# Will this change to a Trainium2 kernel pass its check?

The kernel runs 3 model parts in a row (beit, dsv2, gptneo) on the 8 cores of one Trainium2 chip. It is written with Tile and Bass and kept as a source tree under src/, which a build step joins into one file. The check builds it, runs it in the instruction-level simulator with the race detector on, and compares the outputs with a reference. The source before the change passes.

## The change

~~~diff
--- a/src/common/stream.py
+++ b/src/common/stream.py
@@ -1,8 +1,8 @@
 from typing import NamedTuple
 from src.common.order import after
-RING = 70
+RING = 40
 PIECE = 1024
-BYTES, SMALL = 1 << 19, 1 << 16
+BYTES = 1 << 19
 LIMIT = {"w2": 3 << 19, "w4": 3 << 19, "w5": 3 << 20, "w6": 3 << 20}
 class Load(NamedTuple):
     buf: str
@@ -42,25 +42,24 @@
         if not loads:
             return
         groups = {}
-        for i, p in enumerate(p for load in loads for p in cut(load, self.env.sb[load.buf])):
-            groups.setdefault((p.buf, i if p.bytes > SMALL else None), []).append(p)
+        for p in (p for load in loads for p in cut(load, self.env.sb[load.buf])):
+            groups.setdefault(p.buf, []).append(p)
         assert len(groups) <= RING, f"{stage}: {len(groups)} groups"
-        sems = {key: self.sems[(self.turn + i) % RING] for i, key in enumerate(groups)}
+        sems = {buf: self.sems[(self.turn + i) % RING] for i, buf in enumerate(groups)}
         self.turn += len(groups)
-        done = {(sems[key], 16 * len(pieces)): [self.env.sb[key[0]][:]] for key, pieces in groups.items()}
+        done = {(sems[buf], 16 * len(pieces)): [self.env.sb[buf][:]] for buf, pieces in groups.items()}
         with self.env.tc.tile_critical(name=f"stream_{stage.replace('.', '_')}", done=done) as section:
             self._start(groups, sems, LIMIT.get(stage))
         if gate is not None:
             after(self.env.tc, section, gate)
     def _start(self, groups, sems, limit):
         nc, flying = self.env.nc, []
-        for key, pieces in groups.items():
-            size = sum(p.bytes for p in pieces)
-            while flying and limit and sum(s for s, _, _ in flying) + size > limit:
-                _, sem, value = flying.pop(0)
-                nc.sync.wait_ge(sem, value)
-            for p in pieces:
-                getattr(nc, p.queue).dma_start(p.dst, p.src).then_inc(sems[key], 16)
-            if pieces[0].queue == "sync":
-                flying.append((size, sems[key], 16 * len(pieces)))
+        for buf, pieces in groups.items():
+            for i, p in enumerate(pieces):
+                while flying and limit and sum(f[0] for f in flying) + p.bytes > limit:
+                    _, sem, value = flying.pop(0)
+                    nc.sync.wait_ge(sem, value)
+                getattr(nc, p.queue).dma_start(p.dst, p.src).then_inc(sems[buf], 16)
+                if p.queue == "sync":
+                    flying.append((p.bytes, sems[buf], 16 * (i + 1)))
 
--- a/src/gptneo/plan.py
+++ b/src/gptneo/plan.py
@@ -33,9 +33,9 @@
     blocks = lambda ap: ap.rearrange("(j p) n -> p j n", p=128)
     cache = lambda ap: ap.rearrange("b h r e -> r b h e")
     out = [load._replace(at="w4") for load in vectors.loads("neo", VECTORS, ins)]
-    out += [Load("neo.k_past", whole, cache(ins["gptneo_k_past"][:, :, :, :]), "scalar", "w6")]
+    out += [Load("neo.k_past", whole, cache(ins["gptneo_k_past"][:, :, :, :]), at="w6")]
     out += [Load(f"neo.w_{n}", whole, blocks(ins[f"gptneo_w_{n}"][:, :]), at="w6") for n in "qkv"]
-    out.append(Load("neo.v_past", whole, cache(ins["gptneo_v_past"][:, :, :, :]), "scalar", "w6"))
+    out.append(Load("neo.v_past", whole, cache(ins["gptneo_v_past"][:, :, :, :]), at="w6"))
     out.append(Load("neo.w_o", whole, blocks(ins["gptneo_w_o"][:, :]), at="w6"))
     for c in range(4):
         quarter = ins["gptneo_b_o"][c * QUARTER : (c + 1) * QUARTER]
--- a/src/schedule.py
+++ b/src/schedule.py
@@ -93,6 +93,7 @@
     env.phase("dsv2.experts")
     rows = [dsv2_finish.rows(env, a) for a in range(3)]
     env.stream.issue("w5", env.marks["dsv2.h2T_all0"])
+    env.stream.issue("w6")
     run_all(U(0, range(0, 1)))
     steps(N[2])
     barrier()
@@ -107,7 +108,6 @@
     run_all(U(0, range(6, 7)), D(0))
     dsv2_experts.send(env, 0)
     barrier()
-    env.stream.issue("w6", env.marks["dsv2_up0.last"])
     run_all(U(2, range(0, 5)), first)
     barrier()
     run_all(U(2, range(5, 7)), D(2))
~~~

## Review

The diff regroups the streamed loads by buffer, shrinks RING from 70 to 40 and lets partial counts of one semaphore gate the queue. Starting from its hunk in src/common/stream.py: how are pieces cut, which queue does each get, and where are the ring semaphores allocated?

~~~text
$ cat -n src/common/stream.py | sed -n '1,70p'
1	from typing import NamedTuple
2	from src.common.order import after
3	RING = 70
4	PIECE = 1024
5	BYTES, SMALL = 1 << 19, 1 << 16
6	LIMIT = {"w2": 3 << 19, "w4": 3 << 19, "w5": 3 << 20, "w6": 3 << 20}
7	class Load(NamedTuple):
8	    buf: str
9	    dst: object
10	    src: object
11	    queue: str = "sync"
12	    at: str = ""
13	class Piece(NamedTuple):
14	    buf: str
15	    dst: object
16	    src: object
17	    queue: str
18	    bytes: int
19	def cut(load, tile):
20	    dst, n = load.dst(tile), load.src.shape[-1]
21	    k = next(k for k in range(min(n, PIECE), 0, -1) if n % k == 0)
22	    out = []
23	    for c in range(0, n, k):
24	        to, of = dst[..., c : c + k], load.src[..., c : c + k]
25	        rows = max(1, BYTES // (256 * k)) if len(to.shape) == 3 else 1
26	        for j in range(0, to.shape[1], rows) if len(to.shape) == 3 else (None,):
27	            part = slice(j, min(j + rows, to.shape[1])) if j is not None else None
28	            cut_to, cut_of = (to, of) if part is None else (to[:, part], of[:, part])
29	            size = 2
30	            for s in cut_to.shape:
31	                size *= s
32	            out.append(Piece(load.buf, cut_to, cut_of, load.queue, size))
33	    return out
34	class Stream:
35	    def __init__(self, env, loads):
36	        self.env, self.waiting, self.turn = env, {}, 0
37	        self.sems = [env.tc.alloc_semaphore(f"stream{i}") for i in range(RING)]
38	        for load in loads:
39	            self.waiting.setdefault(load.at or env.sb.bufs[load.buf].first, []).append(load)
40	    def issue(self, stage, gate=None):
41	        loads = self.waiting.pop(stage, ())
42	        if not loads:
43	            return
44	        groups = {}
45	        for i, p in enumerate(p for load in loads for p in cut(load, self.env.sb[load.buf])):
46	            groups.setdefault((p.buf, i if p.bytes > SMALL else None), []).append(p)
47	        assert len(groups) <= RING, f"{stage}: {len(groups)} groups"
48	        sems = {key: self.sems[(self.turn + i) % RING] for i, key in enumerate(groups)}
49	        self.turn += len(groups)
50	        done = {(sems[key], 16 * len(pieces)): [self.env.sb[key[0]][:]] for key, pieces in groups.items()}
51	        with self.env.tc.tile_critical(name=f"stream_{stage.replace('.', '_')}", done=done) as section:
52	            self._start(groups, sems, LIMIT.get(stage))
53	        if gate is not None:
54	            after(self.env.tc, section, gate)
55	    def _start(self, groups, sems, limit):
56	        nc, flying = self.env.nc, []
57	        for key, pieces in groups.items():
58	            size = sum(p.bytes for p in pieces)
59	            while flying and limit and sum(s for s, _, _ in flying) + size > limit:
60	                _, sem, value = flying.pop(0)
61	                nc.sync.wait_ge(sem, value)
62	            for p in pieces:
63	                getattr(nc, p.queue).dma_start(p.dst, p.src).then_inc(sems[key], 16)
64	            if pieces[0].queue == "sync":
65	                flying.append((size, sems[key], 16 * len(pieces)))
~~~

Lines 57 to 65 of src/common/stream.py wait today only for a group's full count, while the diff waits for 16*(i+1) of a buffer whose later pieces may already be started; allocation is at line 37. What do the docs say about semaphore increments of several transfers and their order?

~~~text
$ grep -rnE '[Ss]emaphore.*(race|order|partial|increment)|(race|FIFO|in order|out of order).*([Ss]emaphore|DMA|queue)|(DMA|queue).*(FIFO|in order|out of order)' docs
(library or docs, not printed)
~~~

The diff changes the waits in src/common/stream.py to partial waits, and moves w6 in src/schedule.py to before U(0). Which lines of src issue streams, and which buffers are placed for w6 or take k_past, v_past and the w_ names?

~~~text
$ grep -rnE 'stream\.issue|w6|neo\.(k_past|v_past|w_)|\"w5\"' src
src/gptneo/project.py:5:    mix, w = sb["neo.mixT"], sb["neo.w_o"]
src/gptneo/plan.py:8:    Buf("neo.k_past", (B, HEADS, DH), BF, "dsv2.experts", "neo.attention"),
src/gptneo/plan.py:10:    *(Buf(f"neo.w_{n}", (KT, HEADS * DH), BF, "dsv2.experts", "neo.attention") for n in "qkv"),
src/gptneo/plan.py:11:    Buf("neo.v_past", (B, HEADS, DH), BF, "dsv2.experts", "neo.attention"),
src/gptneo/plan.py:12:    Buf("neo.w_o", (HEADS, D), BF, "dsv2.experts", "neo.attention"),
src/gptneo/plan.py:36:    out += [Load("neo.k_past", whole, cache(ins["gptneo_k_past"][:, :, :, :]), "scalar", "w6")]
src/gptneo/plan.py:37:    out += [Load(f"neo.w_{n}", whole, blocks(ins[f"gptneo_w_{n}"][:, :]), at="w6") for n in "qkv"]
src/gptneo/plan.py:38:    out.append(Load("neo.v_past", whole, cache(ins["gptneo_v_past"][:, :, :, :]), "scalar", "w6"))
src/gptneo/plan.py:39:    out.append(Load("neo.w_o", whole, blocks(ins["gptneo_w_o"][:, :]), at="w6"))
src/gptneo/attention.py:30:        nc.tensor.matmul(mix[:, i : i + 1], lhsT=sb["neo.v_past"][:, b, h, :], rhs=sb["neo.pT"][:, i : i + 1], start=True, stop=True)
src/gptneo/cache.py:5:    src, out = env.sb["neo.k_past"], env.sb["neo.kT"]
src/gptneo/qkv.py:10:            accumulate(nc, ps[:, i, h * B : (h + 1) * B], [(sb[f"neo.w_{n}"][:, j, cols], sb["neo.hT"][:, j, :]) for j in range(KT)])
src/schedule.py:37:    env.stream.issue("s1")
src/schedule.py:39:    env.stream.issue("s2")
src/schedule.py:40:    env.stream.issue("small")
src/schedule.py:45:        env.stream.issue("s3")
src/schedule.py:63:        env.stream.issue("w2", env.marks["beit.up1"])
src/schedule.py:81:    env.stream.issue("w4", env.marks["dsv2.lift"])
src/schedule.py:95:    env.stream.issue("w5", env.marks["dsv2.h2T_all0"])
src/schedule.py:110:    env.stream.issue("w6", env.marks["dsv2_up0.last"])
src/common/stream.py:6:LIMIT = {"w2": 3 << 19, "w4": 3 << 19, "w5": 3 << 20, "w6": 3 << 20}
src/common/env.py:12:        self.stream.issue(name, gate)
src/dsv2/plan.py:71:    late = {"at": "w5"}
~~~

The docs grep pointed to docs/trainium-docs/engines/05-dma-engines.md line 147: the engines of a DMA finish independently. The src grep lists the stages, and w6 places w_q, w_k, w_v, both past caches and w_o, the tensors first placed at dsv2.experts (src/gptneo/plan.py lines 8 to 12). Can increments of several transfers on one semaphore meet a partial count?

~~~text
$ cat -n docs/trainium-docs/engines/05-dma-engines.md | sed -n '129,185p'
(library or docs, not printed)
~~~

The docs grep at docs/trainium-docs/programming-models/02-tile.md line 157 told of an increment that waits for the previous section's count on a listed semaphore. For the partial waits of the diff: which library lines detect a semaphore race or an unordered increment?

~~~text
$ grep -rnE '[Ss]emaphore.?[Rr]ace|different increments|other increments|unordered.*(inc|sem)|ambiguous|partial.*(wait|count)|wait.*partial' lib/concourse
(library or docs, not printed)
~~~

Lines 147 and 152 of the DMA page showed that two transfers in flight on one semaphore can jointly reach a partial count. The library grep pointed to the SemaphoreRace class at line 42 of lib/concourse/race_detector.pyi. Does the file say for which waits and increments the simulator raises that class?

~~~text
$ cat -n lib/concourse/race_detector.pyi | sed -n '1,70p'
(library or docs, not printed)
~~~

The src grep showed that src/gptneo/plan.py places the w6 tensors at dsv2.experts and that lines 36 to 39 load them. Following the diff hunk in that file: which shapes do these tensors have?

~~~text
$ cat -n src/gptneo/plan.py | sed -n '1,48p'
1	from src.common import vectors
2	from src.common.arena import Buf
3	from src.common.stream import Load
4	from src.common.types import BF, F32
5	from src.gptneo.config import B, D, DH, HEADS, KT, PAIRS, PAST, QUARTER, VECTORS
6	BUFS = [
7	    *vectors.bufs("neo", VECTORS, "neo.attention", "dsv2.attention"),
8	    Buf("neo.k_past", (B, HEADS, DH), BF, "dsv2.experts", "neo.attention"),
9	    Buf("neo.kT", (HEADS, B, PAST), BF, "neo.attention", "neo.attention"),
10	    *(Buf(f"neo.w_{n}", (KT, HEADS * DH), BF, "dsv2.experts", "neo.attention") for n in "qkv"),
11	    Buf("neo.v_past", (B, HEADS, DH), BF, "dsv2.experts", "neo.attention"),
12	    Buf("neo.w_o", (HEADS, D), BF, "dsv2.experts", "neo.attention"),
13	    Buf("neo.b_o", (QUARTER,), BF, "dsv2.attention", "end"),
14	    Buf("neo.hT", (KT, B), BF, "neo.cache", "neo.attention"),
15	    Buf("neo.q", (PAIRS,), BF, "neo.attention", "neo.attention"),
16	    Buf("neo.kv", (2, PAIRS), F32, "neo.attention", "neo.attention"),
17	    Buf("neo.qk", (PAIRS,), F32, "neo.attention", "neo.attention"),
18	    Buf("neo.s", (PAIRS,), F32, "neo.attention", "neo.attention"),
19	    Buf("neo.p", (PAST + 1,), F32, "neo.attention", "neo.attention", PAIRS),
20	    Buf("neo.p_new", (PAIRS,), BF, "neo.attention", "neo.attention", PAIRS),
21	    Buf("neo.pT", (PAIRS,), BF, "neo.attention", "neo.attention"),
22	    Buf("neo.new", (PAIRS,), F32, "neo.attention", "neo.attention"),
23	    Buf("neo.mixT", (PAIRS,), BF, "neo.attention", "neo.attention"),
24	    Buf("neo.part", (D,), BF, "neo.attention", "end", B),
25	    Buf("neo.base", (QUARTER,), F32, "neo.attention", "end"),
26	    Buf("neo.y", (QUARTER,), BF, "neo.attention", "end"),
27	    Buf("neo.parts", (D,), BF, "dsv2.attention", "end"),
28	]
29	LANDING = ("neo.parts",)
30	def loads(env):
31	    ins = env.ins
32	    whole = lambda tile: tile[:]
33	    blocks = lambda ap: ap.rearrange("(j p) n -> p j n", p=128)
34	    cache = lambda ap: ap.rearrange("b h r e -> r b h e")
35	    out = [load._replace(at="w4") for load in vectors.loads("neo", VECTORS, ins)]
36	    out += [Load("neo.k_past", whole, cache(ins["gptneo_k_past"][:, :, :, :]), "scalar", "w6")]
37	    out += [Load(f"neo.w_{n}", whole, blocks(ins[f"gptneo_w_{n}"][:, :]), at="w6") for n in "qkv"]
38	    out.append(Load("neo.v_past", whole, cache(ins["gptneo_v_past"][:, :, :, :]), "scalar", "w6"))
39	    out.append(Load("neo.w_o", whole, blocks(ins["gptneo_w_o"][:, :]), at="w6"))
40	    for c in range(4):
41	        quarter = ins["gptneo_b_o"][c * QUARTER : (c + 1) * QUARTER]
42	        out.append(Load("neo.b_o", lambda tile, c=c: tile[32 * c : 32 * c + B], quarter.partition_broadcast(B), at="w4"))
43	    return out
~~~

The src grep showed stream.issue at lines 63, 81, 95 and 110 of src/schedule.py, with the w6 gate on dsv2_up0.last at line 110. Following the schedule hunks: what stands between the old and the new place of w6, and which phase shares that stretch?

~~~text
$ cat -n src/schedule.py | sed -n '58,135p'
58	        dsv2_fold.run(env)
59	        U = lambda t: beit_ffn.run(env, t)
60	        F = lambda t: beit_finish.run(env, t)
61	        warm.spin(env, 4)
62	        pipeline([U(1), U(2), U(3)])
63	        env.stream.issue("w2", env.marks["beit.up1"])
64	        env.phase("dsv2.hand")
65	        weave(F(1), U(0))
66	        norms.load_tables(env, env.marks["beit.up0.last"])
67	        run_all(F(2), F(3), dsv2_hand.run(env), F(0))
68	        warm.spin(env, 8)
69	def second_half(env):
70	    env.phase("dsv2.attention")
71	    landing = [env.sb[n] for n in (*beit_plan.LANDING_LATE, *dsv2_plan.LANDING, *neo_plan.LANDING)]
72	    with env.ex.open("dsv2", landing, 14):
73	        last_attention(env, *experts(env, *second_attention(env)))
74	def second_attention(env):
75	    stages = (dsv2_query.run, dsv2_lift.run, dsv2_attention.run, dsv2_project.run, dsv2_project.norm)
76	    Q, L, A, P, N = ([stage(env, a) for a in range(3)] for stage in stages)
77	    first = [beit_finish.rows(env, t) for t in range(4)]
78	    steps(*first[1:])
79	    steps(*Q)
80	    steps(L[0], Q[0], A[0])
81	    env.stream.issue("w4", env.marks["dsv2.lift"])
82	    steps(L[1], A[0], L[2], A[0], Q[2], P[0], A[2], Q[1], first[1], A[2], A[1], first[2], A[2])
83	    env.phase("dsv2.norm")
84	    steps(N[0], A[1], N[0])
85	    env.tc.no_sync_barrier()
86	    steps(P[2], first[3], A[1], P[1])
87	    run_all(*first[1:])
88	    return N, first[0]
89	def experts(env, N, first):
90	    stages = (dsv2_experts.up, dsv2_experts.down, dsv2_finish.run)
91	    U, D, F = ((lambda a, *columns, stage=stage: stage(env, a, *columns)) for stage in stages)
92	    barrier = env.tc.no_sync_barrier
93	    env.phase("dsv2.experts")
94	    rows = [dsv2_finish.rows(env, a) for a in range(3)]
95	    env.stream.issue("w5", env.marks["dsv2.h2T_all0"])
96	    run_all(U(0, range(0, 1)))
97	    steps(N[2])
98	    barrier()
99	    run_all(U(0, range(1, 3)), N[2])
100	    barrier()
101	    run_all(U(0, range(3, 5)))
102	    steps(N[1])
103	    barrier()
104	    run_all(U(0, range(5, 6)), N[1])
105	    barrier()
106	    beit_finish.send_first(env)
107	    run_all(U(0, range(6, 7)), D(0))
108	    dsv2_experts.send(env, 0)
109	    barrier()
110	    env.stream.issue("w6", env.marks["dsv2_up0.last"])
111	    run_all(U(2, range(0, 5)), first)
112	    barrier()
113	    run_all(U(2, range(5, 7)), D(2))
114	    dsv2_experts.send(env, 2)
115	    barrier()
116	    env.phase("neo.cache")
117	    run_all(F(0))
118	    barrier()
119	    run_all(U(1, range(0, 5)))
120	    barrier()
121	    run_all(F(2))
122	    barrier()
123	    run_all(U(1, range(5, 7)), rows[0])
124	    barrier()
125	    norms.load_tables(env, env.marks["dsv2_up1.last"])
126	    env.phase("neo.last")
127	    norm = neo_norm.run(env)
128	    steps(norm, norm)
129	    barrier()
130	    run_all(D(1))
131	    dsv2_experts.send(env, 1)
132	    run_all(norm)
133	    return rows, F(1)
134	def last_attention(env, rows, finish):
135	    env.phase("neo.attention")
~~~

The src grep showed the w5 stage at line 71 of src/dsv2/plan.py, which has the limit 3 << 20 of src/common/stream.py line 6. Which w5 tensors load on which queue, and is one of them cut into several pieces?

~~~text
$ cat -n src/dsv2/plan.py | sed -n '1,80p'
1	from src.common import vectors
2	from src.common.arena import Buf
3	from src.common.stream import Load
4	from src.common.types import BF, F32, SHARE
5	from src.dsv2.hand import BLOCKS
6	from src.dsv2.config import D, EXPERT, HEADS, HID, KH, KL, KT, KVW, LIFTW, MT, OWN, QW, SHARED, T, TT, VECTORS
7	LAST = ("dsv2.experts", "neo.cache", "dsv2.experts")
8	BUFS = [
9	    *vectors.bufs("dsv2", VECTORS, "dsv2.experts"),
10	    Buf("dsv2.w_q", (2, KH, QW), BF, "start", "beit.ffn"),
11	    Buf("dsv2.w_kv", (2, KH, KVW), BF, "start", "dsv2.hand"),
12	    Buf("dsv2.wf_q", (KH, QW), BF, "beit.ffn", "dsv2.attention"),
13	    *(Buf(f"dsv2.{n}", (TT, 32), BF, "start", "beit.ffn") for n in ("cos", "sin")),
14	    *(Buf(f"dsv2.{n}_own", (32,), BF, "start", "beit.ffn", OWN) for n in ("cos", "sin")),
15	    Buf("dsv2.wide", (TT, 128), BF, "beit.ffn", "beit.ffn"),
16	    *(Buf(f"dsv2.{n}T", (T,), BF, "beit.ffn", "dsv2.attention") for n in ("cos", "sin")),
17	    *(Buf(f"dsv2.{n}_ownT", (OWN,), BF, "beit.ffn", "dsv2.hand") for n in ("cos", "sin")),
18	    Buf("dsv2.latT_own", (BLOCKS, OWN), BF, "dsv2.hand", "dsv2.attention"),
19	    Buf("dsv2.qT", (HEADS, T), BF, "dsv2.attention", "dsv2.norm"),
20	    Buf("dsv2.q_raw", (T,), BF, "dsv2.attention", "dsv2.norm"),
21	    Buf("dsv2.q_norm", (T,), F32, "dsv2.attention", "dsv2.norm"),
22	    Buf("dsv2.q_sin", (T,), F32, "dsv2.attention", "dsv2.norm"),
23	    Buf("dsv2.q_rotT", (T,), BF, "dsv2.attention", "dsv2.norm"),
24	    Buf("dsv2.w_lift", (KL, LIFTW), BF, "start", "dsv2.attention"),
25	    Buf("dsv2.lat_flat", (KL, T), BF, "dsv2.attention", "dsv2.norm"),
26	    Buf("dsv2.kT", (HEADS, T), BF, "dsv2.attention", "dsv2.norm"),
27	    Buf("dsv2.k_rotT", (T,), BF, "dsv2.attention", "dsv2.norm"),
28	    Buf("dsv2.v", (TT, 256), BF, "dsv2.attention", "dsv2.norm"),
29	    *(Buf(f"dsv2.p{i}", (T,), BF, "dsv2.attention", "dsv2.norm") for i in range(4)),
30	    *(Buf(f"dsv2.pT{i}", (HEADS, TT, 128), BF, "dsv2.attention", "dsv2.norm") for i in range(2)),
31	    Buf("dsv2.mixT", (TT, HEADS, 128), BF, "dsv2.attention", "dsv2.norm"),
32	    Buf("dsv2.w_o", (2, D), BF, "start", "dsv2.norm"),
33	    *(Buf(f"dsv2.part{i}", (D,), BF, "dsv2.attention", "neo.attention") for i in range(2)),
34	    Buf("dsv2.x2T", (TT, KT, SHARE), F32, "dsv2.norm", "end"),
35	    Buf("dsv2.h2T", (TT, KT, SHARE), BF, "dsv2.norm", "dsv2.experts"),
36	    Buf("dsv2.gate", (T,), BF, "start", "neo.cache"),
37	    Buf("dsv2.gate_mixed", (T,), BF, "start", "neo.cache"),
38	    Buf("dsv2.w_gate", (KT, HID), BF, "start", "neo.cache"),
39	    Buf("dsv2.w_up", (KT, HID), BF, "beit.ffn", "neo.cache"),
40	    *(Buf(f"dsv2.{n}{i}", (128,), BF, "dsv2.experts", "neo.attention") for n in ("silu", "lifted") for i in range(3)),
41	    *(Buf(f"dsv2.hid{a}", (MT, 128), BF, "dsv2.experts", "neo.last" if a == 1 else LAST[a]) for a in range(TT)),
42	    Buf("dsv2.w_down", (MT, D), BF, "dsv2.norm", "neo.attention"),
43	    *(Buf(f"dsv2.yT{a}", (SHARE, KT), BF, "dsv2.experts", "end") for a in range(TT)),
44	    *(Buf(f"dsv2.y_rows{a}", (D,), BF, first, "end") for a, first in enumerate(("neo.cache", "neo.last", "neo.last"))),
45	    Buf("dsv2.hT", (8, KH, OWN), BF, "beit.qkv", "dsv2.norm"),
46	    Buf("dsv2.latT", (8, BLOCKS, OWN), BF, "beit.qkv", "dsv2.attention"),
47	    Buf("dsv2.parts", (TT, D), BF, "dsv2.attention", "end"),
48	    *(Buf(f"dsv2.h2T_all{a}", (8, KT, SHARE), BF, "dsv2.attention", "end") for a in range(TT)),
49	]
50	HANDED = ("dsv2.hT", "dsv2.latT")
51	LANDING = ("dsv2.parts", *(f"dsv2.h2T_all{a}" for a in range(TT)))
52	def loads(env):
53	    ins = env.ins
54	    whole = lambda tile: tile[:]
55	    blocks = lambda ap: ap.rearrange("(j p) n -> p j n", p=128)
56	    halves = lambda ap: ap.rearrange("(h j p) n -> p h j n", h=2, p=128)
57	    out = vectors.loads("dsv2", VECTORS, ins)
58	    out += [Load(f"dsv2.{n}", whole, ins[f"dsv2_{n}"][:, :].rearrange("(a p) c -> p a c", p=128)) for n in ("cos", "sin")]
59	    out += [Load(f"dsv2.w_{n}", lambda tile, h=h: tile[:, h], halves(ins[f"dsv2_w_{n}"][:, :])[:, h], at=at) for n, at in (("kv", "s1"), ("q", "s2")) for h in (0, 1)]
60	    out.append(Load("dsv2.w_lift", whole, blocks(ins["dsv2_w_lift"][:, :]), at="w2"))
61	    out.append(Load("dsv2.w_o", whole, blocks(ins["dsv2_w_o"][:, :]), at="w2"))
62	    gates = ins["dsv2_gates"][:, :].rearrange("t x -> (t x)")
63	    out.append(Load("dsv2.gate", whole, gates.partition_broadcast(128)))
64	    out.append(Load("dsv2.gate_mixed", lambda tile: tile[:64, :], gates.partition_broadcast(64)))
65	    for n, shared, windows in (("gate", "sg", (("s3", 0, 13), ("w2", 13, 16))), ("up", "su", (("w2", 0, 5), ("w4", 5, 16)))):
66	        for at, a, b in windows:
67	            for cols, src in ((slice(0, EXPERT), ins[f"dsv2_w_{n}"][0]), (slice(EXPERT, HID), ins[f"dsv2_w_{shared}"][:, :])):
68	                dst = lambda tile, a=a, b=b, cols=cols: tile[:, a:b, cols]
69	                out.append(Load(f"dsv2.w_{n}", dst, blocks(src)[:, a:b, :], at=at))
70	    down, shared, full = ins["dsv2_w_down"][0], ins["dsv2_w_sd"][:, :], EXPERT // 128
71	    late = {"at": "w5"}
72	    out.append(Load("dsv2.w_down", lambda tile: tile[:, :full, :], blocks(down[: full * 128]), **late))
73	    out.append(Load("dsv2.w_down", lambda tile: tile[:64, full, :], down[full * 128 :], **late))
74	    out.append(Load("dsv2.w_down", lambda tile: tile[64:, full, :], shared[:64], **late))
75	    out.append(Load("dsv2.w_down", lambda tile: tile[: SHARED - 64, full + 1, :], shared[64:], **late))
76	    return [load._replace(at=load.at or "small") for load in out]
77	def own_loads(env):
78	    return [(f"dsv2.{n}_own", TT, env.ins[f"dsv2_{n}"][:, :].rearrange("(a s t) c -> s a t c", a=TT, s=8)) for n in ("cos", "sin")]
~~~

src/dsv2/plan.py lines 72 to 75 load dsv2.w_down in four parts in w5, and lines 65 to 69 put rows 5 to 15 of dsv2.w_up in w4, whose limit is 3 << 19. The .pyi names the class without its rule. Which dimensions in src decide whether one buffer's pieces exceed a limit?

~~~text
$ grep -rnE '\b(EXPERT|SHARED|HID|MT|KT|KL|LIFTW|DH|HEADS|PAST|D|B|T|TT)\b.* = ' src
src/gptneo/config.py:2:B, D, HEADS, DH, PAST = 16, 2048, 2, 128, 128
src/gptneo/config.py:3:KT, QUARTER = D // 128, D // 4
src/schedule.py:91:    U, D, F = ((lambda a, *columns, stage=stage: stage(env, a, *columns)) for stage in stages)
src/beit/config.py:2:T, D, FF = 512, 1024, 4096 // 8
src/beit/config.py:3:HEADS, DH = 2, 64
src/beit/config.py:4:KT, TT, MT = D // 128, T // 128, FF // 128
src/dsv2/config.py:2:T, D, HALF = 384, 2048, 1024
src/dsv2/config.py:3:HEADS, NOPE, ROPE, DV, LORA = 2, 128, 64, 128, 512
src/dsv2/config.py:4:QW, KVW, LIFTW = HEADS * (NOPE + ROPE), LORA + ROPE, HEADS * (NOPE + DV)
src/dsv2/config.py:5:EXPERT, SHARED = 704, 176
src/dsv2/config.py:6:HID = EXPERT + SHARED
src/dsv2/config.py:7:TT, KH, KT, KL, MT = T // 128, HALF // 128, D // 128, LORA // 128, 7
~~~

Since the diff waits on 16*(i+1) with later pieces in flight on the same semaphore: which docs lines state what the simulator reports for two transfers that share a semaphore?

~~~text
$ grep -rnE 'SemaphoreRace|in flight.*semaphore|race detector.*(semaphore|wait|increment)|simulator.*(semaphore|in flight)' docs/trainium-docs/programming-models
(library or docs, not printed)
~~~

src/dsv2/config.py lines 2 to 7 and src/gptneo/config.py lines 2 and 3 gave the dimensions; the grep in docs/trainium-docs/programming-models showed no line with the simulator's rule. The docs grep pointed to docs/trainium-docs/programming-models/02-tile.md lines 157 and 175. What does Tile order for semaphores listed in a critical section, at ring reuse and within the body?

~~~text
$ cat -n docs/trainium-docs/programming-models/02-tile.md | sed -n '133,186p'
(library or docs, not printed)
~~~

Line 157 of the Tile page showed that Tile counts a semaphore listed in done= and lets this core's next increment on it wait for the previous section's count, while line 169 leaves the order within a body to the kernel. So RING 40 looks safe and the partial waits inside one body stay unordered. The exact rule of the race detector was not printed.

## Verdict

1. The diff gives each buffer one semaphore. Old lines 46 and 57 to 65 of src/common/stream.py gave each piece above SMALL its own and waited for the full count of a group. The new code waits for 16*(i+1).
2. In w4, rows 5 to 15 of dsv2.w_up (src/dsv2/plan.py lines 65 to 69) with EXPERT 704 are cut to 2 rows per piece: 2*128*2*704 = 360448 bytes. Four make 1441792; a fifth passes 3 << 19 = 1572864, so sync waits for 16 at the latest there, while later pieces on the same semaphore are already started.
3. In w6, neo.w_q (KT 16, 256 columns) has two pieces of 524288 bytes, so a wait for its first can meet increments of its second.
4. The DMA page, line 152, says that with two DMAs in flight on one semaphore the later one can fill the count awaited for the earlier one. Between sections Tile holds back this core's increments on a listed semaphore (02-tile.md line 157), but it leaves the inside of a body to the kernel (line 169). This weighs most.
5. RING 40: the ring semaphores are listed in done=, so Tile adds the entry count to the body's own wait_ge and makes this core's increments wait for the previous section's count, which covers reuse.
6. Early w6: src/gptneo/plan.py lines 8 to 12 place its tensors from dsv2.experts on, the phase set at src/schedule.py line 93. The placement code was not read, so a slot or order hazard stays open, with less weight. The data itself is still awaited at full counts.
7. The detector likely reports a semaphore race.

Forecast: semaphore race.

## The check

~~~text
tile_stack_beit_dsv2_gptneo.py: 46 modules, 1427 lines
E   concourse.bass_interp.WorkerRaceCondition: Worker process crashed during simulation: 1 (exit code 1), 2 (exit code 1), 3 (exit code 1), 4 (exit code 1), 5 (exit code 1), 6 (exit code 1), 7 (exit code 1), 8 (exit code 1)
E   Worker 1 raised bass_rust.SemaphoreRace: SP (I-1175) waits for semaphore $131 stream21 >= 16, which can be met by SP (I-1170) (incremented it to 16) and also by SP (I-1171) (incremented it to 32): on hardware the wait may pass after either.
E   (The other workers' errors are in this exception's `raised`, and on stderr.)
1 failed
~~~

## Finding the cause

The check named stream21: SP waits for 16, which instruction I-1170 and also I-1171 can meet, as the partial wait allows. A semaphore per large piece in limited stages would cure it if 40 suffice. Which loads in src belong to the limited stages w2, w4, w5 and w6?

~~~text
$ grep -rnE 'Load\(|at=|_replace|\"w[2-6]\"|\"s[123]\"' src
src/gptneo/plan.py:35:    out = [load._replace(at="w4") for load in vectors.loads("neo", VECTORS, ins)]
src/gptneo/plan.py:36:    out += [Load("neo.k_past", whole, cache(ins["gptneo_k_past"][:, :, :, :]), at="w6")]
src/gptneo/plan.py:37:    out += [Load(f"neo.w_{n}", whole, blocks(ins[f"gptneo_w_{n}"][:, :]), at="w6") for n in "qkv"]
src/gptneo/plan.py:38:    out.append(Load("neo.v_past", whole, cache(ins["gptneo_v_past"][:, :, :, :]), at="w6"))
src/gptneo/plan.py:39:    out.append(Load("neo.w_o", whole, blocks(ins["gptneo_w_o"][:, :]), at="w6"))
src/gptneo/plan.py:42:        out.append(Load("neo.b_o", lambda tile, c=c: tile[32 * c : 32 * c + B], quarter.partition_broadcast(B), at="w4"))
src/schedule.py:37:    env.stream.issue("s1")
src/schedule.py:39:    env.stream.issue("s2")
src/schedule.py:45:        env.stream.issue("s3")
src/schedule.py:63:        env.stream.issue("w2", env.marks["beit.up1"])
src/schedule.py:81:    env.stream.issue("w4", env.marks["dsv2.lift"])
src/schedule.py:95:    env.stream.issue("w5", env.marks["dsv2.h2T_all0"])
src/schedule.py:96:    env.stream.issue("w6")
src/common/stream.py:6:LIMIT = {"w2": 3 << 19, "w4": 3 << 19, "w5": 3 << 20, "w6": 3 << 20}
src/common/stream.py:7:class Load(NamedTuple):
src/common/vectors.py:14:        out.append(Load(f"{layer}.vec_rows", lambda tile, at=at, n=n: tile[at : at + n], ins[source][:].rearrange("(j p) -> j p", p=128), queue))
src/common/exchange.py:14:        return self._send(dst, src, hold, repeat=pattern)
src/beit/plan.py:47:    out = [Load(f"beit.in{t}", whole, ins["beit_x"][t * 128 : (t + 1) * 128, :], ("sync", "scalar")[t % 2]) for t in range(TT)]
src/beit/plan.py:48:    out += [Load(f"beit.w_{n}", whole, blocks(ins[f"beit_w_{n}"][:, :])) for n in "qkv"]
src/beit/plan.py:50:    out.append(Load("beit.bias", whole, windows(ins["beit_pos_bias"])))
src/beit/plan.py:51:    out += [Load(f"beit.{n}", whole, blocks(ins[f"beit_{n}"][:, :])) for n in ("w_o", "w_up", "w_down")]
src/dsv2/plan.py:58:    out += [Load(f"dsv2.{n}", whole, ins[f"dsv2_{n}"][:, :].rearrange("(a p) c -> p a c", p=128)) for n in ("cos", "sin")]
src/dsv2/plan.py:59:    out += [Load(f"dsv2.w_{n}", lambda tile, h=h: tile[:, h], halves(ins[f"dsv2_w_{n}"][:, :])[:, h], at=at) for n, at in (("kv", "s1"), ("q", "s2")) for h in (0, 1)]
src/dsv2/plan.py:60:    out.append(Load("dsv2.w_lift", whole, blocks(ins["dsv2_w_lift"][:, :]), at="w2"))
src/dsv2/plan.py:61:    out.append(Load("dsv2.w_o", whole, blocks(ins["dsv2_w_o"][:, :]), at="w2"))
src/dsv2/plan.py:63:    out.append(Load("dsv2.gate", whole, gates.partition_broadcast(128)))
src/dsv2/plan.py:64:    out.append(Load("dsv2.gate_mixed", lambda tile: tile[:64, :], gates.partition_broadcast(64)))
src/dsv2/plan.py:65:    for n, shared, windows in (("gate", "sg", (("s3", 0, 13), ("w2", 13, 16))), ("up", "su", (("w2", 0, 5), ("w4", 5, 16)))):
src/dsv2/plan.py:69:                out.append(Load(f"dsv2.w_{n}", dst, blocks(src)[:, a:b, :], at=at))
src/dsv2/plan.py:71:    late = {"at": "w5"}
src/dsv2/plan.py:72:    out.append(Load("dsv2.w_down", lambda tile: tile[:, :full, :], blocks(down[: full * 128]), **late))
src/dsv2/plan.py:73:    out.append(Load("dsv2.w_down", lambda tile: tile[:64, full, :], down[full * 128 :], **late))
src/dsv2/plan.py:74:    out.append(Load("dsv2.w_down", lambda tile: tile[64:, full, :], shared[:64], **late))
src/dsv2/plan.py:75:    out.append(Load("dsv2.w_down", lambda tile: tile[: SHARED - 64, full + 1, :], shared[64:], **late))
src/dsv2/plan.py:76:    return [load._replace(at=load.at or "small") for load in out]
~~~

The failure output alone does not tell which section holds I-1170 and I-1171. The question for check.log is whether its lines name the stream section for these instructions.

~~~text
$ cat -n check.log | sed -n '1,60p'
1	INFO:   [cond-exclusive-waw] 7 predicated DRAM writes, 0 Sync edges downgraded to NoSync
2	INFO:   [tile-sched] seeded slot tags at schedule_block entry: 370
3	INFO: coresim phase load the stock activation tables: 0.52s wall, 0.52s cpu in this process
4	INFO: coresim shared blob: 0.04GiB/core x 8 cores = 0.32GiB (poisoned at alloc) less 0.13GiB of inputs used in place; top mems: dsv2_w_up=0.00GiB, dsv2_w_gate=0.00GiB, dsv2_w_down=0.00GiB, dsv2_w_kv=0.00GiB, beit_w_o=0.00GiB, out_1=0.00GiB, dsv2_w_q=0.00GiB, dsv2_parts_1436=0.00GiB; the run needs 0.2GiB (extra 0.0GiB), 0.2GiB fits
5	INFO: coresim phase allocate and poison shared mems (82 mems): 0.03s wall, 0.17s cpu in this process
6	INFO: forking 8 workers one after another
7	Worker: 1, cores: [0]
8	Worker: 2, cores: [1]
9	Worker: 3, cores: [2]
10	Worker: 4, cores: [3]
11	Worker: 5, cores: [4]
12	Worker: 6, cores: [5]
13	Worker: 7, cores: [6]
14	Worker: 8, cores: [7]
15	INFO: coresim phase fork 8 workers: 0.09s wall, 0.08s cpu in this process
16	INFO: coresim phase copy 0.1 GB of inputs into 8 cores (0.1 GB used in place): 0.02s wall, 0.05s cpu in this process
17	Worker 7 failed:
30	bass_rust.SemaphoreRace: SP (I-1175) waits for semaphore $131 stream21 >= 16, which can be met by SP (I-1170) (incremented it to 16) and also by SP (I-1171) (incremented it to 32): on hardware the wait may pass after either.
31	Worker 1 failed:
44	bass_rust.SemaphoreRace: SP (I-1175) waits for semaphore $131 stream21 >= 16, which can be met by SP (I-1170) (incremented it to 16) and also by SP (I-1171) (incremented it to 32): on hardware the wait may pass after either.
45	Worker 4 failed:
58	bass_rust.SemaphoreRace: SP (I-1175) waits for semaphore $131 stream21 >= 16, which can be met by SP (I-1170) (incremented it to 16) and also by SP (I-1171) (incremented it to 32): on hardware the wait may pass after either.
59	Worker 8 failed:
~~~

The diff lowers RING from 70 to 40, and each limited stage must pass the assert on the number of groups. The question here is which vectors the stages load in src/common/vectors.py, since those could add groups to a stage.

~~~text
$ grep -rnE 'VECTORS|def loads|def bufs|Buf\(|first' src/common
src/common/arena.py:5:class Buf(NamedTuple):
src/common/arena.py:9:    first: str
src/common/arena.py:33:    spans = {b.name: (at[b.first], at[b.last]) for b in bufs}
src/common/arena.py:52:        assert self.at[b.first] <= self.now <= self.at[b.last], f"{name} used outside {b.first}..{b.last}"
src/common/stream.py:39:            self.waiting.setdefault(load.at or env.sb.bufs[load.buf].first, []).append(load)
src/common/consts.py:6:    Buf("const.all", (sum(COLS.values()),), BF, "start", "end"),
src/common/consts.py:7:    Buf("const.wide", (P + 1,), F32, "start", "neo.attention"),
src/common/consts.py:8:    Buf("const.idle", (512,), BF, "start", "end"),
src/common/vectors.py:5:def bufs(layer, columns, last, first="start"):
src/common/vectors.py:8:        Buf(f"{layer}.vec_rows", (128,), BF, first, last, n),
src/common/vectors.py:9:        Buf(f"{layer}.vec", (n,), F32, first, last),
src/common/vectors.py:11:def loads(layer, columns, ins, queue="sync"):
~~~

The Load lines showed one w4 weight load per column part of dsv2.w_up, plus small ones. The race messages printed from check.log name SP, stream21 and I-1170, I-1171 and I-1175, but no section. The src/common lines did not show the vector counts.

The message says that SP instruction I-1175 waits for stream21 >= 16, and that I-1170 raised it to 16 and I-1171 to 32. Both are likely pieces of one buffer. The changed issue in src/common/stream.py groups by p.buf alone, so all pieces of a buffer in a stage share a semaphore. The changed _start records 16 * (i + 1) for each piece on the sync queue and starts later pieces while the first is in flight. By the message, the increment of either instruction can meet the 16. Before the change, each piece above SMALL had its own semaphore and waits took a group's full count. In the limited stages, the large pieces, with those of the past caches in w6, come to 10 groups in w2 and w6, 12 in w5 and 7 in w4, where small loads add a few.

~~~diff
--- a/src/common/stream.py
+++ b/src/common/stream.py
@@ -2,7 +2,7 @@
 from src.common.order import after
 RING = 40
 PIECE = 1024
-BYTES = 1 << 19
+BYTES, SMALL = 1 << 19, 1 << 16
 LIMIT = {"w2": 3 << 19, "w4": 3 << 19, "w5": 3 << 20, "w6": 3 << 20}
 class Load(NamedTuple):
     buf: str
@@ -41,25 +41,26 @@
         loads = self.waiting.pop(stage, ())
         if not loads:
             return
-        groups = {}
-        for p in (p for load in loads for p in cut(load, self.env.sb[load.buf])):
-            groups.setdefault(p.buf, []).append(p)
+        groups, limit = {}, LIMIT.get(stage)
+        for i, p in enumerate(p for load in loads for p in cut(load, self.env.sb[load.buf])):
+            groups.setdefault((p.buf, i if limit and p.bytes > SMALL else None), []).append(p)
         assert len(groups) <= RING, f"{stage}: {len(groups)} groups"
-        sems = {buf: self.sems[(self.turn + i) % RING] for i, buf in enumerate(groups)}
+        sems = {key: self.sems[(self.turn + i) % RING] for i, key in enumerate(groups)}
         self.turn += len(groups)
-        done = {(sems[buf], 16 * len(pieces)): [self.env.sb[buf][:]] for buf, pieces in groups.items()}
+        done = {(sems[key], 16 * len(pieces)): [self.env.sb[key[0]][:]] for key, pieces in groups.items()}
         with self.env.tc.tile_critical(name=f"stream_{stage.replace('.', '_')}", done=done) as section:
-            self._start(groups, sems, LIMIT.get(stage))
+            self._start(groups, sems, limit)
         if gate is not None:
             after(self.env.tc, section, gate)
     def _start(self, groups, sems, limit):
         nc, flying = self.env.nc, []
-        for buf, pieces in groups.items():
-            for i, p in enumerate(pieces):
-                while flying and limit and sum(f[0] for f in flying) + p.bytes > limit:
-                    _, sem, value = flying.pop(0)
-                    nc.sync.wait_ge(sem, value)
-                getattr(nc, p.queue).dma_start(p.dst, p.src).then_inc(sems[buf], 16)
-                if p.queue == "sync":
-                    flying.append((p.bytes, sems[buf], 16 * (i + 1)))
+        for key, pieces in groups.items():
+            size = sum(p.bytes for p in pieces)
+            while flying and limit and sum(s for s, _, _ in flying) + size > limit:
+                _, sem, value = flying.pop(0)
+                nc.sync.wait_ge(sem, value)
+            for p in pieces:
+                getattr(nc, p.queue).dma_start(p.dst, p.src).then_inc(sems[key], 16)
+            if pieces[0].queue == "sync":
+                flying.append((size, sems[key], 16 * len(pieces)))
 
~~~

The kernel likely passes. Each wait in a limited stage then asks for the full count of its semaphore in that section, so the report on stream21 should be gone. RING stays 40, w6 stays early and ungated, and both past caches stay on sync. The remaining risk is the early w6 placement, whose code was not read.

~~~text
tile_stack_beit_dsv2_gptneo.py: 46 modules, 1428 lines
Relative error of output 0 in the simulator: 3.436e-03
Relative error of output 1 in the simulator: 5.898e-03
Relative error of output 2 in the simulator: 6.364e-03
1 passed
~~~

The fix was run again with one part left out at a time (lines of the changed kernel):
- src/common/stream.py:5: needed; without it: E   NameError: name 'SMALL' is not defined
- src/common/stream.py:44: needed; without it: E   KeyError: 'b'
- src/common/stream.py:48: not needed, the check passes without it.
- src/common/stream.py:50: needed; without it: E   KeyError: ('beit.in0', None)
- src/common/stream.py:52: not needed, the check passes without it.
- src/common/stream.py:57: not needed, the check passes without it.

What is left of the fix, which passes:

~~~diff
--- a/src/common/stream.py
+++ b/src/common/stream.py
@@ -2,7 +2,7 @@
 from src.common.order import after
 RING = 40
 PIECE = 1024
-BYTES = 1 << 19
+BYTES, SMALL = 1 << 19, 1 << 16
 LIMIT = {"w2": 3 << 19, "w4": 3 << 19, "w5": 3 << 20, "w6": 3 << 20}
 class Load(NamedTuple):
     buf: str
@@ -41,13 +41,13 @@
         loads = self.waiting.pop(stage, ())
         if not loads:
             return
-        groups = {}
-        for p in (p for load in loads for p in cut(load, self.env.sb[load.buf])):
-            groups.setdefault(p.buf, []).append(p)
+        groups, limit = {}, LIMIT.get(stage)
+        for i, p in enumerate(p for load in loads for p in cut(load, self.env.sb[load.buf])):
+            groups.setdefault((p.buf, i if limit and p.bytes > SMALL else None), []).append(p)
         assert len(groups) <= RING, f"{stage}: {len(groups)} groups"
         sems = {buf: self.sems[(self.turn + i) % RING] for i, buf in enumerate(groups)}
         self.turn += len(groups)
-        done = {(sems[buf], 16 * len(pieces)): [self.env.sb[buf][:]] for buf, pieces in groups.items()}
+        done = {(sems[key], 16 * len(pieces)): [self.env.sb[key[0]][:]] for key, pieces in groups.items()}
         with self.env.tc.tile_critical(name=f"stream_{stage.replace('.', '_')}", done=done) as section:
             self._start(groups, sems, LIMIT.get(stage))
         if gate is not None:
~~~

## Why

In src/common/stream.py the change gave all pieces of a buffer in a stage one semaphore, while in the stages of LIMIT _start could wait on the sync queue for 16 * (i + 1), the count up to piece i, with later pieces already started. The check raised SemaphoreRace: the wait of SP (I-1175) for stream21 >= 16 can be met by I-1170 (to 16) and by I-1171 (to 32). The message names neither buffer nor stage. With the per-piece wait, RING 40 and early w6 kept, the reduced fix passed, so regrouping the large pieces was enough. In these runs the kernel failed when large pieces of a buffer shared a semaphore in the stages of LIMIT, and passed, before the change and after the fix, when each piece above SMALL there had its own within its section.

Read before the verdict: src/common/stream.py:1-70, docs/trainium-docs/engines/05-dma-engines.md:129-185, lib/concourse/race_detector.pyi:1-70, src/gptneo/plan.py:1-48, src/schedule.py:58-135, src/dsv2/plan.py:1-80, docs/trainium-docs/programming-models/02-tile.md:133-186.
